# Will this change to a Trainium2 kernel pass its check?

The kernel runs 3 model parts in a row (glmedge, zamba, falcon3) on the 8 cores of one Trainium2 chip. It is written with Tile and Bass and kept as a source tree under src/, which a build step joins into one file. The check builds it, runs it in the instruction-level simulator with the race detector on, and compares the outputs with a reference. The source before the change passes.

## The change

~~~diff
--- a/src/glmedge/order.py
+++ b/src/glmedge/order.py
@@ -7,7 +7,9 @@
     for b in range(2):
         prep.transpose(k, b, 4)
         prep.statistics(k, b)
+    clock.keep(k, 14, 3)
     qkv.project(k, 0, qkv.K)
+    clock.keep(k, 12, 3)
     prep.transpose(k, 2)
     prep.statistics(k, 2)
     qkv.project(k, 0, qkv.V)
@@ -44,14 +46,14 @@
     attention.transpose(k, 1)
     clock.keep(k, 8, 5)
     attention.mix(k, 1)
+    oproj.project(k, 0)
+    oproj.residual(k, 0)
     attention.scores(k, 2)
+    oproj.hand_over(k, 0)
     attention.exponents(k, 2)
     attention.divide(k, 2)
-    clock.keep(k, 16, 5)
-    oproj.project(k, 0)
-    oproj.residual(k, 0)
+    clock.keep(k, 24, 3)
     attention.transpose(k, 2)
-    oproj.hand_over(k, 0)
     attention.mix(k, 2)
     oproj.project(k, 1)
     oproj.residual(k, 1)
~~~

## Review

The diff moves oproj.project and oproj.residual of block 0 ahead of attention.scores of block 2 and oproj.hand_over of block 0 ahead of attention.exponents of block 2, and adds or alters clock.keep calls in src/glmedge/order.py. Which calls surround the two hunks, and in what order do they stand before the change?

~~~text
$ cat -n src/glmedge/order.py | sed -n '1,80p'
1	from src.common import clock, norm, vectors
2	from src.glmedge import attention, down, ffn, oproj, prep, qkv
3	from src.zamba import prep as zprep
4	FRONT, REAR = (0, 1), (2, 3)
5	def emit(k):
6	    clock.keep(k, 42, 3)
7	    for b in range(2):
8	        prep.transpose(k, b, 4)
9	        prep.statistics(k, b)
10	    qkv.project(k, 0, qkv.K)
11	    prep.transpose(k, 2)
12	    prep.statistics(k, 2)
13	    qkv.project(k, 0, qkv.V)
14	    qkv.project(k, 1, qkv.K)
15	    prep.double(k)
16	    prep.turn_tables(k)
17	    norm.spread(k, 0, 5, 6, 3)
18	    prep.scale_tables(k)
19	    vectors.own(k)
20	    qkv.project(k, 0, qkv.Q0)
21	    qkv.project(k, 0, qkv.Q1)
22	    qkv.values(k, 0)
23	    qkv.project(k, 1, qkv.V)
24	    qkv.rotate(k, 0)
25	    qkv.project(k, 1, qkv.Q0)
26	    attention.scores(k, 0)
27	    attention.exponents(k, 0)
28	    attention.divide(k, 0)
29	    qkv.project(k, 1, qkv.Q1)
30	    qkv.project(k, 2, qkv.K)
31	    attention.transpose(k, 0)
32	    qkv.values(k, 1)
33	    qkv.project(k, 2, qkv.V)
34	    attention.mix(k, 0)
35	    qkv.rotate(k, 1)
36	    qkv.project(k, 2, qkv.Q0)
37	    prep.own(k)
38	    attention.scores(k, 1)
39	    qkv.project(k, 2, qkv.Q1)
40	    attention.exponents(k, 1)
41	    qkv.values(k, 2)
42	    attention.divide(k, 1)
43	    qkv.rotate(k, 2)
44	    attention.transpose(k, 1)
45	    clock.keep(k, 8, 5)
46	    attention.mix(k, 1)
47	    attention.scores(k, 2)
48	    attention.exponents(k, 2)
49	    attention.divide(k, 2)
50	    clock.keep(k, 16, 5)
51	    oproj.project(k, 0)
52	    oproj.residual(k, 0)
53	    attention.transpose(k, 2)
54	    oproj.hand_over(k, 0)
55	    attention.mix(k, 2)
56	    oproj.project(k, 1)
57	    oproj.residual(k, 1)
58	    oproj.hand_over(k, 1)
59	    ffn.statistics(k, 0)
60	    for half in range(2):
61	        ffn.project(k, 0, half, (0,))
62	    oproj.project(k, 2)
63	    oproj.residual(k, 2)
64	    ffn.project(k, 0, 0, (1,))
65	    oproj.hand_over(k, 2)
66	    oproj.tell(k)
67	    ffn.project(k, 0, 1, (1,))
68	    ffn.spread(k, 0)
69	    ffn.activate(k, 0)
70	    feed(k, 1)
71	    feed(k, 2)
72	    for span in ((0,), (1,)):
73	        for half in range(2):
74	            ffn.project(k, 3, half, span)
75	    ffn.activate(k, 3)
76	    feed(k, 4)
77	    down.project(k, 0, FRONT + REAR)
78	    feed(k, 5)
79	    zprep.emit(k)
80	    down.project(k, 1, FRONT + REAR)
~~~

Lines 44 to 58 of src/glmedge/order.py show that block 0's projection formerly followed attention.divide(k, 2); by the diff it now stands before attention.scores(k, 2). Which tiles, pools and semaphores do the moved functions project, residual and hand_over in src/glmedge/oproj.py use?

~~~text
$ cat -n src/glmedge/oproj.py | sed -n '1,70p'
1	from src.common import exchange, matmul, norm, stream, vectors
2	from src.common.types import AF, OP
3	from src.glmedge import plan
4	def bank(k, b):
5	    return k.bank[3 - b % 2]
6	def _squares(k, b):
7	    return k.t.sq[:, b % 2]
8	def project(k, b):
9	    s, w = k.s, stream.view(k, plan.WO, 16, 256)
10	    if b == 0:
11	        k.pe.wait_ge(s.full[plan.WO], 32)
12	    k.pe.wait_ge(s.v_act, (2, 3, 3)[b])
13	    if b == 2:
14	        k.pe.wait_ge(s.oproj_dve, 3)
15	    k.pe.wait_ge(s.recv[exchange.MIX][b], 16)
16	    heads = exchange.place(k, exchange.MIX, b)
17	    for m in range(2):
18	        pairs = [(w[:, c, m * 128:(m + 1) * 128], heads[:, c // 2, c % 2 * 128:c % 2 * 128 + 128]) for c in range(16)]
19	        last = matmul.run(k, bank(k, b)[:, m * 128:(m + 1) * 128], pairs)
20	    last.then_inc(s.oproj_pe, 1)
21	def residual(k, b):
22	    t, s, cols, ps = k.t, k.s, slice(b * 128, (b + 1) * 128), bank(k, b)
23	    k.dve.wait_ge(s.own_pool, 2)
24	    k.dve.wait_ge(s.oproj_pe, b + 1)
25	    k.dve.tensor_tensor(out=t.x1[:, :, cols], in0=ps[:, 0:256].rearrange("p (m t) -> p m t", m=2), in1=t.xT[:, :, cols], op=OP.add).then_inc(s.oproj_dve, 1)
26	    for m in range(2):
27	        k.dve.scalar_tensor_tensor(out=t.m_x1[:, b, m * 128:(m + 1) * 128], in0=ps[:, m * 128:(m + 1) * 128], scalar=t.vec[:, vectors.GM + m:vectors.GM + m + 1],
28	                                   in1=t.xTg[:, m, cols], op0=OP.mult, op1=OP.add).then_inc(s.oproj_dve, 1)
29	    k.act.wait_ge(s.oproj_dve, 3 * b + 1)
30	    if b == 2:
31	        k.act.wait_ge(s.ss_pe, 1)
32	    k.act.activation(_squares(k, b), t.x1[:, :, cols], AF.Square).then_inc(s.oproj_act, 1)
33	def hand_over(k, b):
34	    s, ps = k.s, k.bank[5][:, 480 + b:481 + b]
35	    if b == 0:
36	        k.pe.wait_ge(s.own_act, 3)
37	    k.pe.wait_ge(s.oproj_act, b + 1)
38	    norm.partial(k, _squares(k, b), ps)
39	    norm.attach(k, b + 1, ps, k.t.m_x1[:, b, 256:])
40	    k.pool.wait_ge(s.ss_dve, b + 1)
41	    exchange.send(k, exchange.X1, b, k.t.m_x1[:, b, :], s.sent)
42	def tell(k):
43	    k.pool.wait_ge(k.s.oproj_pe, 3)
44	    exchange.tell(k, 0, exchange.MIX)
~~~

The diff also puts clock.keep before and after qkv.project(k, 0, qkv.K), and line 1 of src/glmedge/order.py imports clock from src.common. What does clock.keep issue, on which engine, and which memory does it touch?

~~~text
$ cat -n src/common/clock.py | sed -n '1,40p'
1	def keep(k, n, bank):
2	    k.pe.wait_ge(k.s.const_dve, 1)
3	    if bank == 5:
4	        k.pe.wait_ge(k.s.own_act, 3)
5	    for _ in range(n):
6	        k.pe.matmul(k.bank[bank][:, 0:128], k.t.ones[:], k.t.ones[:], start=True, stop=True)
~~~

In src/common/clock.py lines 1 to 6, keep writes columns 0 to 127 of its bank on PE, without a wait on readers when the bank is 3; oproj.py line 5 places block 0 in bank 3, read by DVE at lines 25 to 28. Which other code names PSUM banks in src/glmedge, src/common and elsewhere?

~~~text
$ grep -rnE 'bank\[|def bank|bank\(k' src
src/common/clock.py:6:        k.pe.matmul(k.bank[bank][:, 0:128], k.t.ones[:], k.t.ones[:], start=True, stop=True)
src/common/norm.py:20:    t, s, ps = k.t, k.s, k.bank[bank][:, first:first + 128 * count]
src/common/partial.py:7:        ps, before = k.bank[banks[i % len(banks)]], i - len(banks)
src/common/arena.py:32:def banks(nc):
src/zamba/link.py:6:    places = [k.bank[6][:, 0:384], k.bank[7][:, 0:256], k.bank[7][:, 256:384]]
src/zamba/link.py:13:    t, s, half = k.t, k.s, k.bank[(0, 1, 4)[r]].bitcast(BF16)
src/zamba/project.py:21:        matmul.run(k, k.bank[b % 2][:, j * 128:(j + 1) * 128], [(_weights(k, plan.V, c, slice(j * 128, j * 128 + 128)), _x(k, c, b)) for c in range(16)])
src/zamba/project.py:24:        matmul.run(k, k.bank[2 + b % 2][:, 0:128], [(w[:, c, :], _x(k, c, b)) for c in range(16)]).then_inc(s.zp_pe, 1)
src/zamba/project.py:39:    k.dve.tensor_tensor(out=t.u[:, 0:4, cols], in0=k.bank[b % 2][:].rearrange("p (j t) -> p j t", j=4), in1=t.bc[:, b, :].unsqueeze(1).to_broadcast([128, 4, 128]), op=OP.mult).then_inc(s.zu_dve, 1)
src/zamba/project.py:40:    k.dve.tensor_tensor(out=t.u[:, 4, cols], in0=k.bank[2 + b % 2][:, 0:128], in1=t.bc[:, b, :], op=OP.mult).then_inc(s.zu_dve, 1)
src/zamba/project.py:53:        last = matmul.run(k, k.bank[7][:, j * 128:(j + 1) * 128], [(_weights(k, plan.Z, c, slice(j * 128, j * 128 + 128)), _x(k, c, b)) for c in range(16)])
src/zamba/project.py:62:    k.dve.tensor_tensor(out=t.zs[:, b % 2, :].rearrange("p (j t) -> p j t", j=4), in0=k.bank[7].rearrange("p (j t) -> p j t", j=4),
src/zamba/dt.py:11:    matmul.run(k, k.bank[4][:, 8 * b:8 * b + 8], pairs).then_inc(s.dt_pe, 1)
src/zamba/dt.py:17:        k.dve.scalar_tensor_tensor(out=t.dx[:, b, :], in0=k.bank[4][:, 8 * b:8 * b + 8], scalar=t.rs[:, 6 + b:7 + b], in1=t.heads[:, 0, :], op0=OP.mult, op1=OP.add).then_inc(s.dt_dve, 1)
src/zamba/dt.py:31:    t, s, ps = k.t, k.s, k.bank[4]
src/zamba/dt.py:49:    t, s, half = k.t, k.s, k.bank[4][:].bitcast(BF16)
src/zamba/gate.py:14:    k.dve.tensor_tensor(out=t.ga[:], in0=k.bank[4][:], in1=t.skipv[:], op=OP.add).then_inc(s.gt_dve, 1)
src/zamba/gate.py:29:    s, ps = k.s, k.bank[5][:, 384 + b:385 + b]
src/zamba/conv.py:11:        ps = k.bank[6 + i][0:64, 0:384]
src/zamba/conv.py:14:        ps = k.bank[i - 2][:, 0:384]
src/zamba/scan.py:10:    ps, cols, row = k.bank[2 + q % 2], slice(b * 128, b * 128 + 128), slice(r * 128, r * 128 + 128)
src/zamba/scan.py:45:        out = k.bank[4][64 * (h % 2):64 * (h % 2) + 64, h // 2 * 128:h // 2 * 128 + 128]
src/zamba/oproj.py:23:    t, s, cols, ps = k.t, k.s, slice(b * 128, (b + 1) * 128), k.bank[5]
src/zamba/oproj.py:39:    outputs.turn(k, 1, b, k.t.x3, k.bank[5][:])
src/glmedge/down.py:22:    t, s, cols, ps = k.t, k.s, slice(b * 128, (b + 1) * 128), k.bank[6 + b % 2]
src/glmedge/down.py:37:    s, ps = k.s, k.bank[6 + b % 2]
src/glmedge/down.py:50:    outputs.turn(k, 0, b, k.t.x2, k.bank[5][:])
src/glmedge/attention.py:11:        ps, u = k.bank[6 + h], 2 * b + h
src/glmedge/attention.py:22:        softmax.exponent(k, t.p[:, u, :n], k.bank[6 + u % 2][:, :n], t.stat[:, 1, u:u + 1], t.stat[:, 2, u:u + 1], config.SCALE).then_inc(s.att_act, 1)
src/glmedge/attention.py:29:    t, s, half = k.t, k.s, k.bank[0][:].bitcast(BF16)
src/glmedge/attention.py:40:    t, s, ps = k.t, k.s, k.bank[1]
src/glmedge/ffn.py:33:        last = matmul.run(k, k.bank[BANKS[f % 2][half]][:, j * 128:(j + 1) * 128], pairs, first, end)
src/glmedge/ffn.py:48:        of = blocks(k.bank[BANKS[f % 2][half]][:, 0:384], 3)
src/glmedge/qkv.py:6:    t, s, ps = k.t, k.s, k.bank[2 + b % 2]
src/glmedge/qkv.py:30:    t, s, ps = k.t, k.s, k.bank[4]
src/glmedge/qkv.py:48:    k.act.activation(k.t.v[:, b, :], k.bank[2 + b % 2][:, 384:512], AF.Copy, scale=k.t.rs[:, b:b + 1]).then_inc(k.s.v_act, 1)
src/glmedge/prep.py:25:        n, half = 4 * b + g, k.bank[BANKS[g]][:].bitcast(BF16)
src/glmedge/prep.py:48:    t, s, half = k.t, k.s, k.bank[4][:].bitcast(BF16)
src/glmedge/prep.py:57:    t, s, half = k.t, k.s, k.bank[5][:].bitcast(BF16)
src/glmedge/oproj.py:4:def bank(k, b):
(54 lines in all)
~~~

The list shows attention.py using banks 6, 7, 0 and 1 at lines 11, 22, 29 and 40. Keep in bank 3 now stands after attention.divide(k, 2). Do scores, exponents or divide make PE wait for the DVE reads at oproj.py lines 26 to 28, or make DVE depend on PE work that the move reorders?

~~~text
$ cat -n src/glmedge/attention.py | sed -n '1,60p'
1	from src.common import consts, exchange, softmax
2	from src.common.types import BF16
3	from src.glmedge import config
4	def scores(k, b):
5	    t, s, n = k.t, k.s, (b + 1) * 128
6	    if b == 0:
7	        k.pe.wait_ge(s.const_pool, consts.MASKS)
8	        k.pe.wait_ge(s.prep_dve, 12)
9	    k.pe.wait_ge(s.qkv_dve, 3 * b + 3)
10	    for h in range(2):
11	        ps, u = k.bank[6 + h], 2 * b + h
12	        if b > 0:
13	            k.pe.wait_ge(s.att_act, u - 1)
14	        k.pe.matmul(ps[:, :n], t.rot[:, 1 + h, b * 128:(b + 1) * 128], t.rot[:, 0, :n], start=True, stop=False)
15	        k.pe.matmul(ps[:, n - 128:n], t.ident[:], t.mask[:], start=False, stop=True).then_inc(s.att_pe, 1)
16	def exponents(k, b):
17	    t, s, n, two = k.t, k.s, (b + 1) * 128, slice(2 * b, 2 * b + 2)
18	    k.dve.wait_ge(s.att_pe, 2 * b + 2)
19	    softmax.shift(k, k.psum[:, 6:8, 0:n], [t.stat[:, i, two] for i in range(4)], config.SCALE, s.att_max, 2 * b)
20	    k.act.wait_ge(s.att_max, 2 * b + 2)
21	    for u in (2 * b, 2 * b + 1):
22	        softmax.exponent(k, t.p[:, u, :n], k.bank[6 + u % 2][:, :n], t.stat[:, 1, u:u + 1], t.stat[:, 2, u:u + 1], config.SCALE).then_inc(s.att_act, 1)
23	def divide(k, b):
24	    t, s, n, two = k.t, k.s, (b + 1) * 128, slice(2 * b, 2 * b + 2)
25	    k.dve.wait_ge(s.att_act, 2 * b + 2)
26	    rows = [(t.p[:, u, :n], t.stat[:, 3, u:u + 1]) for u in (2 * b, 2 * b + 1)]
27	    softmax.divide(k, rows, [t.stat[:, i, two] for i in range(4)], s.att_dve, 3 * b)
28	def transpose(k, b):
29	    t, s, half = k.t, k.s, k.bank[0][:].bitcast(BF16)
30	    k.pe.wait_ge(s.prep_dve, 12)
31	    k.pe.wait_ge(s.att_pt, b)
32	    for h in range(2):
33	        k.pe.wait_ge(s.att_dve, 3 * b + h + 2)
34	        for r in range(b + 1):
35	            last = k.pe.transpose(half[:, h * 384 + r * 128:h * 384 + (r + 1) * 128], t.p[:, 2 * b + h, r * 128:(r + 1) * 128], t.ident[:])
36	    last.then_inc(s.att_tp, 1)
37	    k.act.wait_ge(s.att_tp, b + 1)
38	    k.act.copy(t.pT[:, :, 0:b + 1, b * 128:(b + 1) * 128], half[:, 0:768].rearrange("p (h r t) -> p h r t", h=2, r=3)[:, :, 0:b + 1, :]).then_inc(s.att_pt, 1)
39	def mix(k, b):
40	    t, s, ps = k.t, k.s, k.bank[1]
41	    k.pe.wait_ge(s.v_act, b + 1)
42	    k.pe.wait_ge(s.att_mix, b)
43	    k.pe.wait_ge(s.att_pt, b + 1)
44	    for h in range(2):
45	        for r in range(b + 1):
46	            last = k.pe.matmul(ps[:, h * 128:(h + 1) * 128], t.v[:, r, :], t.pT[:, h, r, b * 128:(b + 1) * 128], start=r == 0, stop=r == b)
47	    last.then_inc(s.att_pv, 1)
48	    k.act.wait_ge(s.att_pv, b + 1)
49	    k.act.copy(t.m_mix[:, b, :], ps[:, 0:256]).then_inc(s.att_mix, 1)
50	    k.pool.wait_ge(s.att_mix, b + 1)
51	    if b == 0:
52	        k.pool.wait_ge(s.entered, 16)
53	    exchange.send(k, exchange.MIX, b, t.m_mix[:, b, :], s.sent)
~~~

In attention.py, the only PE waits of scores for block 2 are qkv_dve and att_act at lines 9 and 13; exponents and divide hold no PE wait, and line 18 of exponents is on DVE. Do norm.partial and norm.attach, called at oproj.py lines 38 and 39, give PE a wait covering the bank 3 reads at lines 26 to 28?

~~~text
$ cat -n src/common/norm.py | sed -n '1,50p'
1	from src.common.types import AF, F32
2	TABLE = "natural_log_exp_and_others"
3	PLAN = [
4	    ("ss", "state", 13824, [128, 12], F32), ("rs", "state", 13888, [128, 12], F32), ("eight", "state", 13952, [128, 8], F32),
5	    ("bc", "state", 9216, [128, 6, 128], F32),
6	]
7	def eps_tile(k, eps):
8	    return {1e-6: k.t.eps6, 1e-5: k.t.eps5}[eps]
9	def gathered(k, n, parts, width, eps):
10	    k.act.wait_ge(k.s.norm_act, 3 * n - 3)
11	    k.act.activation(k.t.eight[:], parts, AF.Copy, accum_out=k.t.ss[:, n:n + 1]).then_inc(k.s.norm_act, 1)
12	    root(k, slice(n, n + 1), width, eps, 3 * n - 2)
13	def root(k, cols, width, eps, before):
14	    t, s = k.t, k.s
15	    k.act.wait_ge(s.norm_act, before)
16	    k.act.activation(t.rs[:, cols], t.ss[:, cols], AF.Ln, bias=eps_tile(k, eps)[:], scale=1.0 / width).then_inc(s.norm_act, 1)
17	    k.act.wait_ge(s.norm_act, before + 1)
18	    k.act.activation(t.rs[:, cols], t.rs[:, cols], AF.Exp, scale=-0.5).then_inc(s.norm_act, 1)
19	def spread(k, n, bank, ready, count=1, first=0):
20	    t, s, ps = k.t, k.s, k.bank[bank][:, first:first + 128 * count]
21	    k.pe.wait_ge(s.norm_act, ready)
22	    k.pe.wait_ge(s.bc_act, n)
23	    for i in range(count):
24	        last = k.pe.matmul(ps[:, i * 128:(i + 1) * 128], t.rs[:, n + i:n + i + 1].to_broadcast([128, 128]), t.identf[:], start=True, stop=True)
25	    last.then_inc(s.norm_pe, count)
26	    k.act.wait_ge(s.norm_pe, n + count)
27	    k.act.copy(t.bc[:, n % 6:n % 6 + count, :], ps.rearrange("p (i t) -> p i t", i=count)).then_inc(s.bc_act, count)
28	def partial(k, squares, out, last=True):
29	    blocks = squares.shape[1]
30	    for m in range(blocks):
31	        ins = k.pe.matmul(out, squares[:, m, :], k.t.ones[:, 0:1], start=m == 0, stop=m == blocks - 1)
32	    if last:
33	        ins.then_inc(k.s.ss_pe, 1)
34	def attach(k, count, ps, message):
35	    k.dve.wait_ge(k.s.ss_pe, count)
36	    k.dve.tensor_copy(message.bitcast(F32), ps).then_inc(k.s.ss_dve, 1)
~~~

norm.partial and norm.attach at src/common/norm.py lines 28 to 36 add no PE wait, so the wait on oproj_act at oproj.py line 37 remains to be weighed. The added early keeps also write bank 3. Line 25 of prep.py uses BANKS. Do prep.transpose and prep.statistics hold bank 3 then?

~~~text
$ cat -n src/glmedge/prep.py | sed -n '1,75p'
1	from src.common import clock, consts, norm, vectors
2	from src.common.types import AF, BF16, OP
3	from src.glmedge import config
4	BANKS = (0, 1, 6, 7)
5	def fetch(k, b):
6	    sem = (k.s.x0, k.s.x1, k.s.x2)[b]
7	    k.sp.dma_start(out=k.t.x[:, b, :], in_=k.ins["glmedge_x"][b * 128:(b + 1) * 128, :]).then_inc(sem, 16)
8	def gain(k):
9	    t, s = k.t, k.s
10	    k.dve.wait_ge(s.early, 16)
11	    k.dve.tensor_copy(t.gainf[:], t.gain[:]).then_inc(s.tab_dve, 1)
12	def double(k):
13	    t, s = k.t, k.s
14	    k.dve.wait_ge(s.angles, 32)
15	    for to, of in ((t.cosd, t.cosn), (t.sind, t.sinn)):
16	        k.dve.tensor_copy(to[:, :, 0:64].rearrange("p b (i two) -> p b i two", two=2), of[:].unsqueeze(3).to_broadcast([128, 3, 32, 2])).then_inc(s.tab_dve, 1)
17	def transpose(k, b, fill=0):
18	    t, s = k.t, k.s
19	    chunks = t.x[:, b, :].rearrange("p (q k) -> p q k", k=16)
20	    if b == 0:
21	        k.pe.wait_ge(s.const_dve, consts.IDENT)
22	        k.dve.wait_ge(s.tab_dve, 1)
23	    k.pe.wait_ge((s.x0, s.x1, s.x2)[b], 16)
24	    for g in range(4):
25	        n, half = 4 * b + g, k.bank[BANKS[g]][:].bitcast(BF16)
26	        if n >= 4:
27	            k.pe.wait_ge(s.prep_dve, n - 3)
28	        for i in range(4):
29	            last = k.pe.transpose(half[:, i * 128:(i + 1) * 128], chunks[:, :, 4 * g + i], t.ident[:])
30	        last.then_inc(s.prep_pe, 1)
31	        clock.keep(k, fill, 3)
32	        k.dve.wait_ge(s.prep_pe, n + 1)
33	        k.dve.tensor_tensor(out=t.xg[:, 4 * g:4 * g + 4, b * 128:(b + 1) * 128], in0=half[:, 0:512].rearrange("p (i t) -> p i t", i=4),
34	                            in1=t.gainf[:, 4 * g:4 * g + 4].unsqueeze(2).to_broadcast([128, 4, 128]), op=OP.mult).then_inc(s.prep_dve, 1)
35	def statistics(k, b):
36	    k.act.wait_ge((k.s.x0, k.s.x1, k.s.x2)[b], 16)
37	    k.act.wait_ge(k.s.stat_act, b)
38	    k.act.activation(k.t.junk[:], k.t.x[:, b, :], AF.Square, accum_out=k.t.ss[:, b:b + 1]).then_inc(k.s.stat_act, 1)
39	    k.act.wait_ge(k.s.stat_act, b + 1)
40	    k.act.wait_ge(k.s.const_dve, consts.IDENT)
41	    norm.root(k, slice(b, b + 1), config.FEATURES, config.EPS, 2 * b)
42	def scale_tables(k):
43	    k.dve.wait_ge(k.s.tab_act, 1)
44	    k.dve.wait_ge(k.s.bc_act, 3)
45	    rows = k.t.bc[:, 0:3, :].rearrange("p b t -> p (b t)").unsqueeze(1).to_broadcast([128, 2, 384])
46	    k.dve.tensor_tensor(out=k.t.tables[:], in0=k.t.tables[:], in1=rows, op=OP.mult).then_inc(k.s.tab_dve, 1)
47	def turn_tables(k):
48	    t, s, half = k.t, k.s, k.bank[4][:].bitcast(BF16)
49	    k.pe.wait_ge(s.tab_dve, 3)
50	    for i, of in enumerate((t.cosd, t.sind)):
51	        for b in range(3):
52	            last = k.pe.transpose(half[:, (3 * i + b) * 128:(3 * i + b + 1) * 128], of[:, b, :], t.ident[:])
53	    last.then_inc(s.tab_pe, 1)
54	    k.act.wait_ge(s.tab_pe, 1)
55	    k.act.copy(t.tables[:].rearrange("p i (q b) -> p i b q", b=3), half[:, 0:768].rearrange("p (i b q) -> p i b q", i=2, b=3)).then_inc(s.tab_act, 1)
56	def own(k):
57	    t, s, half = k.t, k.s, k.bank[5][:].bitcast(BF16)
58	    k.pe.wait_ge(s.small, vectors.SMALL)
59	    for m in range(2):
60	        for b in range(3):
61	            k.pe.transpose(half[:, m * 384 + b * 128:m * 384 + (b + 1) * 128], t.xown[:, b, m * 128:(m + 1) * 128], t.ident[:])
62	    vectors.turn(k, half[:, 768:800], half[:, 800:928])
63	    k.act.wait_ge(s.vec_pe, 1)
64	    k.act.copy(t.vec[:], half[:, 768:800]).then_inc(s.own_act, 1)
65	    k.act.copy(t.xT[:], half[:, 0:768].rearrange("p (m t) -> p m t", m=2)).then_inc(s.own_act, 1)
66	    k.act.copy(t.wdt[:], half[:, 800:928].rearrange("p (c k) -> p k c", c=8)).then_inc(s.own_act, 1)
67	    k.pool.wait_ge(s.own_act, 2)
68	    for m in range(2):
69	        k.pool.tensor_scalar(out=t.xTg[:, m, :], in0=t.xT[:, m, :], scalar1=t.vec[:, vectors.GM + m:vectors.GM + m + 1], scalar2=None, op0=OP.mult).then_inc(s.own_pool, 1)
~~~

prep.py line 4 places the transposes in banks 0, 1, 6 and 7 and line 31 already runs keeps in bank 3 there, on PE like the early keeps. Does src/glmedge/qkv.py place block 0, K in bank 2, when does block 1 enter bank 3, and which reads and counts empty it?

~~~text
$ cat -n src/glmedge/qkv.py | sed -n '1,50p'
1	from src.common import consts, matmul, stream
2	from src.common.types import AF, OP
3	from src.glmedge import plan
4	K, Q0, Q1, V = range(4)
5	def project(k, b, i):
6	    t, s, ps = k.t, k.s, k.bank[2 + b % 2]
7	    kv, q = stream.view(k, plan.WKV, 2, 16, 128), stream.view(k, plan.WQ, 16, 256)
8	    x, out = t.xg[:, :, b * 128:(b + 1) * 128], ps[:, i * 128:(i + 1) * 128]
9	    if i == K:
10	        if b == 0:
11	            k.pe.wait_ge(s.full[plan.WKV], 32)
12	        elif b == 2:
13	            k.pe.wait_ge(s.v_act, 1)
14	        k.pe.wait_ge(s.prep_dve, 4 * b + 4)
15	    elif (i, b) == (Q0, 0):
16	        k.pe.wait_ge(s.full[plan.WQ], 32)
17	    if i == V:
18	        matmul.run(k, out, [(x[:, c, :], kv[:, 1, c, :]) for c in range(16)])
19	        return
20	    w = kv[:, 0] if i == K else q[:, :, i * 128 - 128:i * 128]
21	    last = matmul.run(k, out, [(w[:, c, :], x[:, c, :]) for c in range(16)])
22	    if i < Q1:
23	        return
24	    last.then_inc(s.qkv_pe, 1)
25	    k.act.wait_ge(s.qkv_pe, b + 1)
26	    if b == 2:
27	        k.act.wait_ge(s.qkv_dve, 3)
28	    k.act.copy(t.raw[:, b % 2], ps[:, 0:384].rearrange("p (i t) -> p i t", i=3)).then_inc(s.qkv_act, 1)
29	def rotate(k, b):
30	    t, s, ps = k.t, k.s, k.bank[4]
31	    three, cols = [128, 3, 128], slice(b * 128, (b + 1) * 128)
32	    table = lambda i: t.tables[:, i, cols].unsqueeze(1).to_broadcast(three)
33	    k.pe.wait_ge(s.const_dve, consts.PERM)
34	    k.pe.wait_ge(s.tab_act, 1)
35	    k.pe.wait_ge(s.qkv_act, b + 1)
36	    k.pe.wait_ge(s.qkv_dve, 3 * b)
37	    k.pe.matmul(ps[:, 0:384], t.perm[:], t.raw[:, b % 2].rearrange("p i t -> p (i t)"), start=True, stop=True).then_inc(s.perm_pe, 1)
38	    k.dve.wait_ge(s.qkv_act, b + 1)
39	    k.dve.wait_ge(s.tab_dve, 4)
40	    k.dve.wait_ge(s.qkv_dve, 3 * b)
41	    k.dve.tensor_tensor(out=t.ra[:], in0=t.raw[:, b % 2], in1=table(0), op=OP.mult).then_inc(s.qkv_dve, 1)
42	    k.dve.wait_ge(s.perm_pe, b + 1)
43	    k.dve.tensor_tensor(out=t.rb[:], in0=ps[:, 0:384].rearrange("p (i t) -> p i t", i=3), in1=table(1), op=OP.mult).then_inc(s.qkv_dve, 1)
44	    k.dve.wait_ge(s.qkv_dve, 3 * b + 2)
45	    k.dve.tensor_tensor(out=t.rot[:, :, cols], in0=t.ra[:], in1=t.rb[:], op=OP.add).then_inc(s.qkv_dve, 1)
46	def values(k, b):
47	    k.act.wait_ge(k.s.norm_act, 2 * b + 2)
48	    k.act.activation(k.t.v[:, b, :], k.bank[2 + b % 2][:, 384:512], AF.Copy, scale=k.t.rs[:, b:b + 1]).then_inc(k.s.v_act, 1)
~~~

In qkv.py line 6 block 0 uses bank 2 and block 1 bank 3, and both early keeps precede block 1's projection on PE, closing that pair; PE waits qkv_act at line 35 and v_act at oproj.py line 12 before bank 3 is reused. Where are x1, m_x1, sq, rot, p and WO placed, and with what neighbours?

~~~text
$ grep -rnE '"(x1|m_x1|sq|xT|xTg|rot|p|pT|stat|junk|raw|ra|rb|v|xg|m_mix|vec)", "|WO\b' src
src/common/vectors.py:4:    ("rows", "const", 4864, [32, 128], BF16), ("vec", "const", 5120, [128, 32], F32), ("heads", "const", 5248, [128, 3, 8], BF16),
src/common/exchange.py:3:KIND = ("mix", "x1", "part", "x2", "zpart")
src/common/exchange.py:12:    ("m_mix", "message", 0, [128, 3, 256], BF16), ("m_x1", "message", 1536, [128, 3, 258], BF16),
src/glmedge/plan.py:3:    ("x", "gather", 12384, [128, 3, 2048], BF16), ("xg", "gather", 24768, [128, 16, 384], BF16),
src/glmedge/plan.py:4:    ("xT", "state", 0, [128, 2, 384], BF16), ("xTg", "state", 1536, [128, 2, 384], F32), ("x1", "state", 4608, [128, 2, 384], F32),
src/glmedge/plan.py:6:    ("p", "keys", 0, [128, 6, 384], BF16), ("pT", "keys", 4608, [128, 2, 3, 384], BF16), ("junk", "keys", 9216, [128, 2048], BF16),
src/glmedge/plan.py:7:    ("cosd", "keys", 13312, [128, 3, 128], BF16), ("sind", "keys", 14080, [128, 3, 128], BF16), ("stat", "keys", 14848, [128, 4, 6], F32),
src/glmedge/plan.py:8:    ("tables", "scratch", 0, [128, 2, 384], F32), ("raw", "scratch", 3072, [128, 2, 3, 128], BF16),
src/glmedge/plan.py:9:    ("ra", "scratch", 5632, [128, 3, 128], F32), ("rb", "scratch", 7168, [128, 3, 128], F32), ("rot", "scratch", 8704, [128, 3, 384], BF16),
src/glmedge/plan.py:10:    ("v", "scratch", 11008, [128, 3, 128], BF16),
src/glmedge/plan.py:12:    ("sq", "scratch", 11776, [128, 2, 2, 128], BF16),
src/glmedge/plan.py:14:WKV, WQ, WO, WGU, WD = 0, 1, 2, (3, 6), (9, 10, 0)
src/glmedge/loads.py:14:    to, of = stream.view(k, plan.WO, 16, 256), _w(k, "w_o").rearrange("(k p) c -> p k c", p=128)
src/glmedge/loads.py:15:    return [(plan.WO, None, [(to[:, a:a + 8, :], of[:, a:a + 8, :]) for a in (0, 8)])] + _halves(k, plan.WGU[0], "w_gate")
src/glmedge/oproj.py:9:    s, w = k.s, stream.view(k, plan.WO, 16, 256)
src/glmedge/oproj.py:11:        k.pe.wait_ge(s.full[plan.WO], 32)
~~~

The offsets show sq at 11776 follows v, 11008 plus 128*3*2 bytes, and plan.py places x and xg in gather, 12384 and 24768; the WO entry at loads.py line 15 has None as its second field. Where do the MIX and X1 messages land in src/common/exchange.py, and which waits guard an earlier X1 send against peers still reading x or xg?

~~~text
$ cat -n src/common/exchange.py | sed -n '1,60p'
1	from src.common.types import BF16, F32, GROUPS, I32
2	MIX, X1, PART, X2, ZPART = range(5)
3	KIND = ("mix", "x1", "part", "x2", "zpart")
4	TO_EACH = (False, False, True, False, True)
5	WIDTH = (256, 258, 258, 258, 258)
6	BYTES = 3 * 3 * 8 * 258 * 2
7	SPARE = 12384
8	CREDITS = 2
9	PLAN = [
10	    ("g_mix", "gather", 0, [128, 3, 8, 256], BF16), ("g_x2", "gather", 0, [128, 3, 8, 258], BF16),
11	    ("g_x1", "gather", 12384, [128, 3, 8, 258], BF16), ("g_part", "gather", 24768, [128, 3, 8, 258], BF16),
12	    ("m_mix", "message", 0, [128, 3, 256], BF16), ("m_x1", "message", 1536, [128, 3, 258], BF16),
13	    ("m_x2", "message", 3104, [128, 3, 258], BF16), ("m_part", "message", 4672, [128, 2, 8, 258], BF16),
14	]
15	def place(k, kind, b):
16	    return (k.t.g_mix, k.t.g_x1, k.t.g_part, k.t.g_x2, k.t.g_part)[kind][:, b]
17	def sums(k, kind, b):
18	    return place(k, kind, b)[:, :, 256:258].bitcast(F32).rearrange("p r o -> p (r o)")
19	def enter(k):
20	    k.pool.remote_sem_update_broadcast(k.s.entered, k.s.told, bir_kernel_barrier=GROUPS)
21	def to_all(k, out, message, here, sent):
22	    k.pool.remote_dma_broadcast_einops(out.bitcast(I32), message.bitcast(I32), remote_sem=here, local_sem=sent, repeat="R p c -> S p R c")
23	def to_columns(k, out, message, here, sent):
24	    k.pool.remote_dma_broadcast_einops(out.bitcast(I32), message.bitcast(I32), remote_sem=here, local_sem=sent, repeat="R p c -> S p (R c)")
25	def to_each(k, out, message, here, sent):
26	    k.pool.remote_dma_broadcast_einops(out.bitcast(I32), message.bitcast(I32), remote_sem=here, local_sem=sent, rearrange="R p S c -> S p R c")
27	def send(k, kind, b, message, sent):
28	    out, here = place(k, kind, b)[:, :, 0:message.shape[-1]], k.s.recv[kind][b]
29	    if TO_EACH[kind]:
30	        to_each(k, out, message, here, sent)
31	    else:
32	        to_all(k, out, message, here, sent)
33	def tell(k, c, kind):
34	    k.pool.remote_sem_update_broadcast(k.s.credit[c], k.s.told, release=[place(k, kind, b) for b in range(3)])
~~~

exchange.py line 11 lands X1 at gather 12384, on x; receipt of MIX 0 follows each peer's transposes on PE and statistics on ACT by order.py lines 7 to 34. Still open is keep(24, 3) against oproj.py line 27. Does the documentation say how the race detector decides order, by semaphores or by time?

~~~text
$ grep -rnE '[Rr]ace detect|happens.before|vector clock|data race' docs
(library or docs, not printed)
~~~

docs/trainium-docs/memories/02-psum.md line 206 says that the detector treats unordered accesses by two engines to one bank and quadrant as a conflict regardless of bytes, deciding by order. Does any helper in src/common, softmax and exchange included, give PE a wait between oproj.residual(k, 0) and keep(24, 3)?

~~~text
$ grep -rnE '\.pe\.|pe\.wait|oproj_dve|oproj_act' src/common
src/common/clock.py:2:    k.pe.wait_ge(k.s.const_dve, 1)
src/common/clock.py:4:        k.pe.wait_ge(k.s.own_act, 3)
src/common/clock.py:6:        k.pe.matmul(k.bank[bank][:, 0:128], k.t.ones[:], k.t.ones[:], start=True, stop=True)
src/common/norm.py:21:    k.pe.wait_ge(s.norm_act, ready)
src/common/norm.py:22:    k.pe.wait_ge(s.bc_act, n)
src/common/norm.py:24:        last = k.pe.matmul(ps[:, i * 128:(i + 1) * 128], t.rs[:, n + i:n + i + 1].to_broadcast([128, 128]), t.identf[:], start=True, stop=True)
src/common/norm.py:31:        ins = k.pe.matmul(out, squares[:, m, :], k.t.ones[:, 0:1], start=m == 0, stop=m == blocks - 1)
src/common/partial.py:9:            k.pe.wait_ge(act if before % 2 == 0 else dve, before // 2 + 1)
src/common/partial.py:26:        last = k.pe.matmul(out, k.t.ident[:], parts[:, r, 0:256], start=r == 0, stop=r == 7)
src/common/outputs.py:9:        last = k.pe.transpose(half[:, m * 128:(m + 1) * 128], own[:, m, b * 128:(b + 1) * 128], k.t.ident[:])
src/common/vectors.py:37:    k.pe.wait_ge(k.s.small, SMALL)
src/common/vectors.py:40:        k.pe.transpose(steps[:, c * 16:(c + 1) * 16], of[:, c, :], k.t.ident[0:16, 0:16])
src/common/vectors.py:41:    k.pe.transpose(rows, k.t.rows[:], k.t.ident[0:32, 0:32]).then_inc(k.s.vec_pe, 1)
src/common/matmul.py:4:        ins = k.pe.matmul(out, lhsT, rhs, start=first and i == 0, stop=last and i == len(pairs) - 1)
src/common/sems.py:8:    oproj_pe oproj_dve oproj_act ss_pe ss_dve
~~~

The src/common list shows no PE wait in softmax or exchange and no PE wait on oproj_dve, and the attention.py and norm.py calls between oproj.residual(k, 0) and keep(24, 3) hold none on it either, so the pair stays unordered. The early keeps, the X1 landing and the queue order came out closed on the lines that were read. Does the check report the conflict in bank 3?

## Verdict

1. The change moves project and residual of block 0 ahead of attention.scores(k, 2), hand_over ahead of exponents, and puts keep(24, 3) before attention.transpose(k, 2). Keeps in bank 3 also surround the first K projection.
2. Early keeps: prep.py line 4 uses banks 0, 1, 6, 7; qkv.py line 6 gives block 0 bank 2 and block 1 bank 3, later on PE. Closed.
3. Bank 3 reuse by project(k, 0): qkv.py line 35 waits for the raw copy, oproj.py line 12 for v_act 2. Closed.
4. X1 lands on x (exchange.py line 11, plan.py line 3). MIX 0 comes after each peer's transposes and statistics in engine order. Closed.
5. Queues: on PE, scores for block 2 waits for earlier qkv_dve and att_act increments; hand_over waits for oproj_act, which needs one oproj_dve increment. No cycle was found.
6. Decisive: oproj.py line 5 puts block 0 in bank 3. DVE reads it at line 25 and twice at line 27. Formerly the keep wrote bank 5 before project, and project(k, 2) waits for oproj_dve 3 at line 14. Now keep(24, 3) follows hand_over, whose oproj_act wait covers, through line 29, only oproj_dve 1. For bank 3, clock.py lines 1 to 6 wait on no reader, and neither do scores, exponents, divide, norm.partial or norm.attach on PE. The keep's writes to columns 0 to 127 are unordered with the line 27 reads: a data race.

Forecast: data race.

## The check

~~~text
tile_stack_glmedge_zamba_falcon3.py: 46 modules, 1648 lines
E   concourse.bass_interp.WorkerRaceCondition: Worker process crashed during simulation: 1 (exit code 1), 2 (exit code 1), 3 (exit code 1), 4 (exit code 1), 5 (exit code 1), 6 (exit code 1), 7 (exit code 1), 8 (exit code 1)
E   Worker 1 raised bass_rust.PsumBankConflict: PSUM bank conflict (core 0): PE WRITE(psum) and the earlier DVE READ(psum) both use PSUM bank 3, partitions 0-31, and nothing orders them: the earlier instruction is DVE instruction #49 and engine PE is only synchronized with DVE instructions through #48. Two engines may not access one 2048-byte PSUM bank within the same 32-partition quadrant at the same time, reads included and whether or not their bytes overlap (here partitions 0-127 on DVE and 0-127 on PE): the bank is one single-ported RAM per partition and the hardware does not arbitrate. On trn2 the NEFF runs to completion and NRT reports TRAINIUM_NC_ERROR_TYPE_PSUM_COLLISION (NRT_EXEC_COMPLETED_WITH_ERR, code 1004), a colliding read can return corrupted data and a colliding Activation or DVE write is mostly dropped; measured for every pairing of a PE write, an Activation read or write and a DVE read or write in one block, clean across quadrants and across banks. Order the two with a semaphore wait, or put them on different banks. (neuron-cc's scheduler fences such pairs, in a pas
E   Prior Instruction I-988 : DVE TensorScalarPtr out=[dt.bfloat16@timed_kernel/m_x1_124_set:[[774, 128], [1, 128]]] in=[dt.float32@psum_set+1536:[[4096, 128], [1, 128]], dt.float32@timed_kernel/vec_106_set:[[32, 128], [1, 1]], dt.float32@timed_kernel/xTg_133_set:[[768, 128], [1, 128]]] op0=AluOpType.mult reverse0=False op1=AluOpType.add reverse1=False apply_transpose=False is_tensor_scalar_addr=False is_scalar_tensor_tensor=True is_tensor_tensor_scan=False negate_second_output=False  update:S[oproj_dve]++1 layer=timed_kernel
E   Current Instruction I-1020 :  PE Matmult wait:S[const_dve]>=1 out=[dt.float32@psum_set+1536:[[4096, 128], [1, 128]]] in=[dt.bfloat16@timed_kernel/ones_98_set:[[128, 128], [1, 128]], dt.bfloat16@timed_kernel/ones_98_set:[[128, 128], [1, 128]]] start_tensor_calc=True stop_tensor_calc=True tile_size=(128, 128) tile_position=(0, 0)  layer=timed_kernel
E   Prior READ AP: PhysicalAccessPattern(ap=[[4096, 128], [1, 128]], offset=1536, dtype=dt.float32, dynamic_ap_info=None, memref='psum', memsetref='psum_set', shape_register=None, bass_ap=None)
E   Current WRITE AP: PhysicalAccessPattern(ap=[[4096, 128], [1, 128]], offset=1536, dtype=dt.float32, dynamic_ap_info=None, memref='psum', memsetref='psum_set', shape_register=None, bass_ap=None)
E   Prior Instruction Traceback:
E     File "test_sim_stack_glmedge_zamba_falcon3.py", line 1161, in test_tile_stack_glmedge_zamba_falcon3
E       _rtest()
E     File "test_sim_stack_glmedge_zamba_falcon3.py", line 867, in test_tile_stack_glmedge_zamba_falcon3
E       _ret = tile_stack_glmedge_zamba_falcon3_kernel(tc, ins, outs)
E     File "src/main.py:16, in tile_stack_glmedge_zamba_falcon3_kernel
E       schedule__run(tc, ins, outs)
E     File "src/schedule.py:149, in schedule__run
E       glmedge_order__emit(k)
E     File "src/glmedge/order.py:50, in glmedge_order__emit
E       glmedge_oproj__residual(k, 0)
E     File "src/glmedge/oproj.py:27, in glmedge_oproj__residual
E       k.dve.scalar_tensor_tensor(out=t.m_x1[:, b, m * 128:(m + 1) * 128], in0=ps[:, m * 128:(m + 1) * 128], scalar=t.vec[:, common_vectors__GM + m:common_vectors__GM + m + 1],
E   Current Instruction Traceback:
E     File "test_sim_stack_glmedge_zamba_falcon3.py", line 1161, in test_tile_stack_glmedge_zamba_falcon3
E       _rtest()
E     File "test_sim_stack_glmedge_zamba_falcon3.py", line 867, in test_tile_stack_glmedge_zamba_falcon3
E       _ret = tile_stack_glmedge_zamba_falcon3_kernel(tc, ins, outs)
E     File "src/main.py:16, in tile_stack_glmedge_zamba_falcon3_kernel
E       schedule__run(tc, ins, outs)
E     File "src/schedule.py:149, in schedule__run
E       glmedge_order__emit(k)
E     File "src/glmedge/order.py:55, in glmedge_order__emit
E       common_clock__keep(k, 24, 3)
E     File "src/common/clock.py:6, in common_clock__keep
E       k.pe.matmul(k.bank[bank][:, 0:128], k.t.ones[:], k.t.ones[:], start=True, stop=True)
E   (The other workers' errors are in this exception's `raised`, and on stderr.)
1 failed
~~~

## Finding the cause

The check reports a bank 3 conflict between oproj.py line 27 and the keep at order.py line 55, PE being synchronized with DVE only up to one instruction short of the read. A PE wait on oproj_dve is the candidate cure. Which lines of src increment or wait on oproj_dve, and do other blocks reuse the semaphore?

~~~text
$ grep -rnE 'oproj_dve|oproj_act' src
src/common/sems.py:8:    oproj_pe oproj_dve oproj_act ss_pe ss_dve
src/glmedge/ffn.py:24:            k.pe.wait_ge(s.oproj_dve, 9)
src/glmedge/oproj.py:14:        k.pe.wait_ge(s.oproj_dve, 3)
src/glmedge/oproj.py:25:    k.dve.tensor_tensor(out=t.x1[:, :, cols], in0=ps[:, 0:256].rearrange("p (m t) -> p m t", m=2), in1=t.xT[:, :, cols], op=OP.add).then_inc(s.oproj_dve, 1)
src/glmedge/oproj.py:28:                                   in1=t.xTg[:, m, cols], op0=OP.mult, op1=OP.add).then_inc(s.oproj_dve, 1)
src/glmedge/oproj.py:29:    k.act.wait_ge(s.oproj_dve, 3 * b + 1)
src/glmedge/oproj.py:32:    k.act.activation(_squares(k, b), t.x1[:, :, cols], AF.Square).then_inc(s.oproj_act, 1)
src/glmedge/oproj.py:37:    k.pe.wait_ge(s.oproj_act, b + 1)
~~~

The earlier list of plan.py lines omitted some, so the neighbours of x1, sq and rot in their regions are not fully known. With residual of block 0 now ahead of scores of block 2, does another tile in src/glmedge/plan.py overlap x1 or sq while attention still reads it?

~~~text
$ cat -n src/glmedge/plan.py | sed -n '1,30p'
1	from src.common.types import BF16, F32
2	PLAN = [
3	    ("x", "gather", 12384, [128, 3, 2048], BF16), ("xg", "gather", 24768, [128, 16, 384], BF16),
4	    ("xT", "state", 0, [128, 2, 384], BF16), ("xTg", "state", 1536, [128, 2, 384], F32), ("x1", "state", 4608, [128, 2, 384], F32),
5	    ("x2", "state", 7680, [128, 2, 384], BF16), ("hid", "message", 12928, [128, 6, 384], BF16),
6	    ("p", "keys", 0, [128, 6, 384], BF16), ("pT", "keys", 4608, [128, 2, 3, 384], BF16), ("junk", "keys", 9216, [128, 2048], BF16),
7	    ("cosd", "keys", 13312, [128, 3, 128], BF16), ("sind", "keys", 14080, [128, 3, 128], BF16), ("stat", "keys", 14848, [128, 4, 6], F32),
8	    ("tables", "scratch", 0, [128, 2, 384], F32), ("raw", "scratch", 3072, [128, 2, 3, 128], BF16),
9	    ("ra", "scratch", 5632, [128, 3, 128], F32), ("rb", "scratch", 7168, [128, 3, 128], F32), ("rot", "scratch", 8704, [128, 3, 384], BF16),
10	    ("v", "scratch", 11008, [128, 3, 128], BF16),
11	    ("gs", "scratch", 0, [128, 2, 768], F32), ("silu", "scratch", 12800, [128, 3, 768], F32),
12	    ("sq", "scratch", 11776, [128, 2, 2, 128], BF16),
13	]
14	WKV, WQ, WO, WGU, WD = 0, 1, 2, (3, 6), (9, 10, 0)
15	FULL_WD = (32, 32, 64)
~~~

The grep over src shows oproj_dve incremented at oproj.py lines 25 and 28, with PE waits at line 14 for block 2 and ffn.py line 24, and plan.py shows x1 and sq ending where x2 and silu begin. Does a PE wait for three increments ahead of the keep order the bank 3 reads?

The message names a DVE read of bank 3 at oproj.py line 27, issued from oproj.residual(k, 0) at order.py line 50, and a PE write from clock.keep(k, 24, 3) at order.py line 55. The residual increments oproj_dve three times, at lines 25 and 28. PE reaches the keep after hand_over, whose wait on oproj_act covers the Square of line 32, which in turn waits for only the first oproj_dve increment. PE thus has no order with the two reads of line 27. The changed line clock.keep(k, 24, 3) replaced a keep in bank 5 ahead of the projection. Returning to bank 5 likely leaves a conflict with the tensor_copy of norm.py line 36, so bank 3 stays and a wait for all three increments is added.

~~~diff
--- a/src/glmedge/order.py
+++ b/src/glmedge/order.py
@@ -52,6 +52,7 @@
     oproj.hand_over(k, 0)
     attention.exponents(k, 2)
     attention.divide(k, 2)
+    k.pe.wait_ge(k.s.oproj_dve, 3)
     clock.keep(k, 24, 3)
     attention.transpose(k, 2)
     attention.mix(k, 2)
~~~

The kernel passes. The three increments for block 0 depend on oproj_pe 1 and own_pool 2, both produced by earlier work, so the wait should not block and should order both line 27 reads before the keep.

~~~text
tile_stack_glmedge_zamba_falcon3.py: 46 modules, 1649 lines
Relative error of output 0 in the simulator: 4.443e-03
Relative error of output 1 in the simulator: 6.791e-03
Relative error of output 2 in the simulator: 7.878e-03
1 passed
~~~

## Why

In src/glmedge/order.py the change puts clock.keep(k, 24, 3) after oproj.hand_over(k, 0), so PE writes PSUM bank 3, which DVE reads in oproj.residual(k, 0). The hand_over wait on oproj_act reaches, through the ACT Square at oproj.py line 32, just the first oproj_dve increment; the reads at line 27 come after it. The changed kernel failed with PsumBankConflict between a line 27 read and that keep. A PE wait for oproj_dve 3 before the keep was the sole edit after that run, and the check passed. The runs do not show whether the second line 27 read conflicts by itself.

In these runs, a PE write to bank 3 after block 0's residual failed behind a wait covering one oproj_dve increment, and held behind a wait for three, the count oproj.project(k, 2) also awaits.

Read before the verdict: src/glmedge/order.py:1-80, src/glmedge/oproj.py:1-70, src/common/clock.py:1-40, src/glmedge/attention.py:1-60, src/common/norm.py:1-50, src/glmedge/prep.py:1-75, src/glmedge/qkv.py:1-50, src/common/exchange.py:1-60.
